# Will this change to a Trainium2 kernel pass its check?

The kernel runs 3 model parts in a row (pe, gru, lumina) on the 8 cores of one Trainium2 chip. It is written with Tile and Bass and kept as a source tree under src/, which a build step joins into one file. The check builds it, runs it in the instruction-level simulator with the race detector on, and compares the outputs with a reference. The source before the change passes.

## The change

~~~diff
--- a/src/pe/attention.py
+++ b/src/pe/attention.py
@@ -1,6 +1,5 @@
 from concourse import mybir
 from src.common import attend
-from src.common.warm import warm
 from src.pe import config as c
 AF = mybir.ActivationFunctionType
 BLOCKS = (512, 768, 1024, 0, 256)
@@ -18,10 +17,8 @@
     b, i, (at, w) = p // 6, p % 6 // 3, CHUNKS[p % 3]
     u = use(p)
     s.mx.wait(nc.tensor, u - 1)
-    if p == 0:
-        s.ht.wait(nc.tensor, 10)
-        s.qb.wait(nc.tensor, 6)
-        s.vv.wait(nc.tensor, 5)
+    s.ht.wait(nc.tensor, 10)
+    s.qb.wait(nc.tensor, 5)
     s.ro.wait(nc.tensor, 12 if b else 10)
     q = slice(128 * tile(b, i), 128 * tile(b, i) + 128)
     for h, x in enumerate(AB):
@@ -58,6 +55,8 @@
     s.ex.wait(nc.tensor, n - 1)
     if n == 0:
         s.t1.wait(nc.tensor, 6)
+        s.qb.wait(nc.tensor, 6)
+        s.vv.wait(nc.tensor, 5)
         s.fr.wait(nc.tensor, 6)
     q = slice(BLOCKS[b], BLOCKS[b] + Q)
     for kt in range(2):
@@ -103,10 +102,7 @@
         s.nd.up(attend.weigh(nc, out, cut(ps), cut(rc)))
 def programs(nc, a, t, k, s):
     n_blocks = len(BLOCKS)
-    pairs = iter(range(6 * n_blocks))
-    for _ in range(6):
-        score_pair(nc, a, t, s, next(pairs))
-        warm(nc, a, t, 3)
+    pairs = iter(range(6, 6 * n_blocks))
     turn_maxima(nc, a, t, k, s, 0)
     scores(nc, a, t, s, 0)
     for n in range(PER * n_blocks):
@@ -126,7 +122,9 @@
         if n % PER == PER - 1:
             invert(nc, a, t, s, n // PER)
     for b in range(n_blocks):
-        for p in range(6 * b, 6 * b + 6):
+        if b == 0:
+            negate(nc, t, s, 0)
+        for p in range(6 * b, 6 * b + 6) if b else ():
             max_pair(nc, a, t, s, p)
             if p % 6 == 3:
                 negate(nc, t, s, 2 * b)
--- a/src/pe/front.py
+++ b/src/pe/front.py
@@ -3,10 +3,11 @@
 from src.lumina import load as l_load
 from src.pe import attention, ln_a, load, proj, qkv
 from src.pe import config as c
-PE = """H12 T0 H3 T1 H2 B K0 T2 Q0 T3 V0 c0 c1 T4 c2 V1 c3 T5 c4 c5 K1 k0 T6 Q1 q0 T7 V2 k1 T8 q1 V3 T9 K2 Q2
-        k2 V4 q2"""
-ACT = "W T0 T1 B K0 D0 T2 Q0 D1 T3 V0 c0 c1 T4 c2 V1 c3 T5 c4 c5 K1 T6 Q1 T7 V2 T8 V3 T9 K2 Q2 V4"
-DVE = "S0 G0 S1 N0 G1 A W S2 N1 G2 S3 N2 G3 S4 N3 G4 S5 N4 G5 S6 N5 G6 S7 N6 G7 S8 N7 G8 S9 N8 G9 k0 q0 N9 k1 q1 k2 q2"
+PE = """H12 T0 H3 T1 H2 B K0 T2 Q0 T3 V0 c0 c1 T4 c2 c3 T5 c4 c5 K1 k0 T6 Q1 q0 T7 V1 k1 T8 q1 T9 K2 k2
+        P0 V2 P1 V3 P2 Q2 P3 V4 q2 P4 H2 P5 H2"""
+ACT = "W T0 T1 B K0 D0 T2 Q0 D1 T3 V0 c0 c1 T4 c2 c3 T5 c4 c5 K1 T6 Q1 T7 V1 T8 T9 K2 V2 V3 Q2 V4"
+DVE = """S0 G0 S1 N0 G1 A W S2 N1 G2 S3 N2 G3 S4 N3 G4 S5 N4 G5 S6 N5 G6 S7 N6 G7 S8 N7 G8 S9 N8 G9 k0 q0 N9 k1 q1 k2
+         M0 M1 M2 M3 q2 M4 M5"""
 UNIT = {"K": lambda g: 2 * g, "Q": lambda g: 2 * g + 1}
 def steps(order):
     for step in order.split():
@@ -32,6 +33,8 @@
                 warm(nc, a, t, i, 6)
             elif op == "c":
                 qkv.table_block(nc, a, t, k, s, i)
+            elif op == "P":
+                attention.score_pair(nc, a, t, s, i)
             elif op == "V":
                 qkv.values(nc, a, t, s, i)
             elif op in "KQ":
@@ -60,6 +63,8 @@
                 ln_a.aggregate(nc, t, s, i)
             elif op == "N":
                 ln_a.normalize(nc, t, s, i)
+            elif op == "M":
+                attention.max_pair(nc, a, t, s, i)
             elif op == "A":
                 ln_a.gain(nc, t, s, stream, tk)
             elif op == "W":
~~~

## Review

The diff moves score_pair and max_pair for pairs 0 to 5 from src/pe/attention.py into the orders of src/pe/front.py and lowers the qb wait from 6 to 5. What do score_pair, max_pair and negate wait on and write in src/pe/attention.py before the change?

~~~text
$ cat -n src/pe/attention.py | sed -n '1,80p'
1	from concourse import mybir
2	from src.common import attend
3	from src.common.warm import warm
4	from src.pe import config as c
5	AF = mybir.ActivationFunctionType
6	BLOCKS = (512, 768, 1024, 0, 256)
7	Q, PER = 256, 5
8	CHUNKS = ((0, 512), (512, 512), (1024, 256))
9	SPREAD = ((1, 0), (1, 0), (1, 1), (1, 1), (0, 0))
10	AB = ("A", "B")
11	def head(h):
12	    return slice(64 * h, 64 * h + 64)
13	def tile(b, i):
14	    return BLOCKS[b] // 128 + i
15	def use(p):
16	    return 2 * p + p // 6
17	def score_pair(nc, a, t, s, p):
18	    b, i, (at, w) = p // 6, p % 6 // 3, CHUNKS[p % 3]
19	    u = use(p)
20	    s.mx.wait(nc.tensor, u - 1)
21	    if p == 0:
22	        s.ht.wait(nc.tensor, 10)
23	        s.qb.wait(nc.tensor, 6)
24	        s.vv.wait(nc.tensor, 5)
25	    s.ro.wait(nc.tensor, 12 if b else 10)
26	    q = slice(128 * tile(b, i), 128 * tile(b, i) + 128)
27	    for h, x in enumerate(AB):
28	        last = nc.tensor.matmul(a.bank((u + h) % 3, w), lhsT=t["Q" + x][head(h), q], rhs=t["K" + x][head(h), at : at + w], start=True, stop=True)
29	    s.s.up(last)
30	def max_pair(nc, a, t, s, p):
31	    s.s.wait(nc.vector, p + 1)
32	    i = p // 3
33	    for h in range(2):
34	        s.mx.up(attend.maxima(nc, a.bank((use(p) + h) % 3, CHUNKS[p % 3][1]), t["mx"][:, i % 2, h, p % 3 : p % 3 + 1]))
35	def negate(nc, t, s, i):
36	    s.mx.wait(nc.vector, use(3 * i + 2) + 2)
37	    s.nm.up(attend.negate(nc, t["mx"][:, i % 2, :, :], t["nmx"][:, tile(i // 2, i % 2), :]))
38	def turn_maxima(nc, a, t, k, s, b):
39	    u = use(6 * b + 5) + 2
40	    s.mx.wait(nc.tensor, u - 2)
41	    s.nm.wait(nc.tensor, 2 * b + 2)
42	    for i in range(2):
43	        for h in range(2):
44	            row = slice(64 - 64 * h, 65 - 64 * h)
45	            last = nc.tensor.transpose(a.bank_bf(u % 3, 128, rows=row, at=128 * i), t["nmx"][:, tile(b, i), h : h + 1], k.ident)
46	    s.nt.up(last)
47	def store_maxima(nc, a, t, s, b):
48	    u = use(6 * b + 5) + 2
49	    s.nt.wait(nc.vector, b + 1)
50	    s.fr.wait(nc.vector, 6)
51	    for h, x in enumerate(AB):
52	        row = slice(64 - 64 * h, 65 - 64 * h)
53	        last = nc.vector.tensor_copy(t["Q" + x][row, BLOCKS[b] : BLOCKS[b] + Q], a.bank_bf(u % 3, 256, rows=row))
54	    s.mx.up(last)
55	def scores(nc, a, t, s, n):
56	    b, pair = n // PER, 4 + 2 * (n % 2)
57	    s.mx.wait(nc.tensor, use(6 * b + 5) + 3)
58	    s.ex.wait(nc.tensor, n - 1)
59	    if n == 0:
60	        s.t1.wait(nc.tensor, 6)
61	        s.fr.wait(nc.tensor, 6)
62	    q = slice(BLOCKS[b], BLOCKS[b] + Q)
63	    for kt in range(2):
64	        j = 2 * (n % PER) + kt
65	        for h, x in enumerate(AB):
66	            last = nc.tensor.matmul(a.bank(pair + h, Q, at=Q * kt), lhsT=t["K" + x][:, 128 * j : 128 * j + 128], rhs=t["Q" + x][:, q], start=True, stop=True)
67	    s.st2.up(last)
68	def exponentials(nc, a, t, s, n):
69	    s.st2.wait(nc.scalar, n + 1)
70	    s.po.wait(nc.scalar, n - 2)
71	    s.ex.up(nc.scalar.activation(t["PT"][:, n % 3, :], a.bank(4 + 2 * (n % 2), 1024), AF.Exp, scale=c.SCALE))
72	def weigh(nc, a, t, s, n):
73	    b = n // PER
74	    s.ex.wait(nc.tensor, n + 1)
75	    if n % PER == 0:
76	        s.nd.wait(nc.tensor, 2 * b)
77	    for kt in range(2):
78	        j = 2 * (n % PER) + kt
79	        for h in range(2):
80	            last = nc.tensor.matmul(a.bank(3, Q, at=Q * h), lhsT=t["V"][:, j, 64 * h : 64 * h + 128], rhs=t["PT"][:, n % 3, 512 * h + Q * kt : 512 * h + Q * kt + Q],
~~~

score_pair writes banks (u + h) % 3, so 0 to 2, and waits on mx, ht, qb, vv and ro; scores uses banks 4 to 7. The front now interleaves pairs with V and Q steps. In which order does src/pe/front.py, named by the diff, run these steps?

~~~text
$ cat -n src/pe/front.py | sed -n '1,80p'
1	from src.common.sems import sems
2	from src.common.warm import warm
3	from src.lumina import load as l_load
4	from src.pe import attention, ln_a, load, proj, qkv
5	from src.pe import config as c
6	PE = """H12 T0 H3 T1 H2 B K0 T2 Q0 T3 V0 c0 c1 T4 c2 V1 c3 T5 c4 c5 K1 k0 T6 Q1 q0 T7 V2 k1 T8 q1 V3 T9 K2 Q2
7	        k2 V4 q2"""
8	ACT = "W T0 T1 B K0 D0 T2 Q0 D1 T3 V0 c0 c1 T4 c2 V1 c3 T5 c4 c5 K1 T6 Q1 T7 V2 T8 V3 T9 K2 Q2 V4"
9	DVE = "S0 G0 S1 N0 G1 A W S2 N1 G2 S3 N2 G3 S4 N3 G4 S5 N4 G5 S6 N5 G6 S7 N6 G7 S8 N7 G8 S9 N8 G9 k0 q0 N9 k1 q1 k2 q2"
10	UNIT = {"K": lambda g: 2 * g, "Q": lambda g: 2 * g + 1}
11	def steps(order):
12	    for step in order.split():
13	        yield step[0], int(step[1:] or 0)
14	def section(tc, a, t, k, ins, stream):
15	    nc = tc.nc
16	    s = sems(tc, "pf", "vt vec bm be ws st ag ve rs hr tr ht cd ct cs pj qb rt t1 qc ro fr pv vv s mx nm nt st2 ex po ln rc nd pp wo fin")
17	    done = {}
18	    a.used.clear()
19	    with tc.tile_critical(name="pe_front", done=done):
20	        tk = load.first(nc, t, ins, stream)
21	        nc.scalar.preload_act_table_set("natural_log_exp_and_others")
22	        tk |= load.second(nc, t, ins, stream, tk)
23	        for i in range(c.TILES):
24	            ln_a.rstd(nc, t, k, s, i)
25	        qkv.frame(nc, t, s)
26	        for op, i in steps(PE):
27	            if op == "T":
28	                ln_a.transpose(nc, a, t, k, s, i)
29	            elif op == "B":
30	                ln_a.biases(nc, a, t, s, stream, tk)
31	            elif op == "H":
32	                warm(nc, a, t, i, 6)
33	            elif op == "c":
34	                qkv.table_block(nc, a, t, k, s, i)
35	            elif op == "V":
36	                qkv.values(nc, a, t, s, i)
37	            elif op in "KQ":
38	                qkv.project(nc, a, t, s, UNIT[op](i))
39	            else:
40	                qkv.rotate(nc, a, t, k, s, UNIT[op.upper()](i))
41	        for op, i in steps(ACT):
42	            if op == "D":
43	                qkv.duplicate(nc, t, s, stream, tk, i)
44	            elif op == "W":
45	                ln_a.scale_weights(nc, t, s, stream, tk, nc.scalar, range(3))
46	            elif op == "T":
47	                ln_a.evacuate(nc, a, t, s, i)
48	            elif op == "B":
49	                ln_a.store_biases(nc, a, t, s, stream, tk)
50	            elif op == "c":
51	                qkv.store_block(nc, a, t, s, i)
52	            elif op == "V":
53	                qkv.store_values(nc, a, t, s, i)
54	            else:
55	                qkv.add_bias(nc, a, t, s, UNIT[op](i))
56	        for op, i in steps(DVE):
57	            if op == "S":
58	                ln_a.stats(nc, t, s, stream, tk, i)
59	            elif op == "G":
60	                ln_a.aggregate(nc, t, s, i)
61	            elif op == "N":
62	                ln_a.normalize(nc, t, s, i)
63	            elif op == "A":
64	                ln_a.gain(nc, t, s, stream, tk)
65	            elif op == "W":
66	                ln_a.scale_weights(nc, t, s, stream, tk, nc.vector, range(3, 8))
67	            else:
68	                qkv.combine(nc, a, t, s, UNIT[op.upper()](i))
69	        attention.programs(nc, a, t, k, s)
70	        s.vv.wait(nc.sync, 5)
71	        s.ro.wait(nc.sync, 12)
72	        tk["w_down"] = load.down(nc, t, ins, stream, 1)
73	        tk |= l_load.modulation(nc, t, ins, stream)
74	        proj.fold_scale(nc, t, s, stream, tk)
75	        for eng in (nc.vector, nc.scalar, nc.tensor, nc.gpsimd):
76	            s.fin.up(eng.drain(fusable=True))
77	        done[(s.fin.sem, 4)] = a.touched()
78	    return tk
~~~

front.py lines 26 to 68 show that each engine runs its own order, but not the waits or banks inside the steps; warm at line 32 receives 6. Hazards named: banks 0 to 7 shared between pairs, qkv steps and H2 warm-ups; Q2 columns read unwritten; the counts qb, vv and ro; engine order. Which definitions, waits and banks does src/pe/qkv.py hold, the module imported at line 4?

~~~text
$ grep -rnE 'def |\.wait\(|\.up\(|bank|^[A-Z]' src/pe/qkv.py
4:AF = mybir.ActivationFunctionType
5:ALU = mybir.AluOpType
6:def unit(m):
9:def frame(nc, t, s):
10:    s.rs.wait(nc.gpsimd, c.TILES)
13:        s.fr.wait(nc.gpsimd, s.fr.n)
14:        s.fr.up(nc.gpsimd.memset(t[name][rows, :], value))
15:def duplicate(nc, t, s, stream, tk, j):
19:        s.cd.up(rope.duplicate(nc, t["csrow"], t["csdup"], c.TILES, j, h))
20:def block(x):
22:def table_block(nc, a, t, k, s, x):
24:    s.cd.wait(nc.tensor, 2 * j + 2)
25:    s.cs.wait(nc.tensor, x - 1)
27:        last = rope.transpose(nc, t["csdup"], j, tile + n, w, n, k.ident, a.bank(4 + x % 2, 128 * w))
28:    s.ct.up(last)
29:def store_block(nc, a, t, s, x):
31:    s.ct.wait(nc.scalar, x + 1)
32:    s.cs.up(nc.scalar.copy(t[("cosT", "sinT")[j]][:, at : at + 128 * w], a.bank(4 + x % 2, 128 * w)))
33:def project(nc, a, t, s, m):
35:    s.ws.wait(nc.tensor, 8)
36:    s.ht.wait(nc.tensor, (at + n) // 128)
37:    s.qb.wait(nc.tensor, m - 1)
38:    ps = a.bank(2 + m % 2, n)
41:    s.pj.up(last)
42:def add_bias(nc, a, t, s, m):
44:    s.be.wait(nc.scalar, 2)
45:    s.pj.wait(nc.scalar, m + 1)
46:    s.qb.up(nc.scalar.activation(t["qk0"][:, col, at : at + n], a.bank(2 + m % 2, n), AF.Identity, bias=t["beff"][:, col : col + 1]))
47:def rotate(nc, a, t, k, s, m):
49:    s.qb.wait(nc.tensor, m + 1)
50:    s.cs.wait(nc.tensor, 6)
51:    s.t1.wait(nc.tensor, m - 1)
52:    s.rt.up(nc.tensor.matmul(a.bank(4 + m % 2, n), lhsT=k.rot, rhs=t["qk0"][:, col, at : at + n], start=True, stop=True))
53:def combine(nc, a, t, s, m):
57:    s.cs.wait(nc.vector, 6)
58:    s.rt.wait(nc.vector, m + 1)
59:    s.t1.up(nc.vector.tensor_tensor(out=tmp, in0=a.bank(4 + m % 2, n), in1=t["sinT"][:, cols], op=ALU.mult))
60:    s.qc.up(nc.vector.tensor_tensor(out=q, in0=q, in1=t["cosT"][:, cols], op=ALU.mult))
61:    s.qc.wait(nc.vector, m + 1)
64:        s.ro.up(nc.vector.tensor_tensor(out=t[name][rows, cols], in0=q[rows], in1=tmp[rows], op=ALU.add))
(50 lines in all)
~~~

project uses bank 2 + m % 2 and waits qb m - 1; rotate and table blocks use banks 4 and 5; combine raises ro. The grep listed no column ranges for unit, and its output did not reach values. Which columns does unit give, and which banks and vv waits do values and store_values, called in front.py lines 36 and 53, have?

~~~text
$ cat -n src/pe/qkv.py | sed -n '1,80p'
1	from concourse import mybir
2	from src.common import rope
3	from src.pe import config as c
4	AF = mybir.ActivationFunctionType
5	ALU = mybir.AluOpType
6	def unit(m):
7	    at, n = c.GROUPS[m // 2]
8	    return (0 if m % 2 else 1), at, n, ("QA", "QB") if m % 2 else ("KA", "KB")
9	def frame(nc, t, s):
10	    s.rs.wait(nc.gpsimd, c.TILES)
11	    jobs = [(name, slice(half, half + 64), 0.0) for name, half in (("QA", 64), ("QB", 0), ("KA", 64), ("KB", 0))]
12	    for name, rows, value in jobs + [("KA", slice(64, 65), 1.0), ("KB", slice(0, 1), 1.0)]:
13	        s.fr.wait(nc.gpsimd, s.fr.n)
14	        s.fr.up(nc.gpsimd.memset(t[name][rows, :], value))
15	def duplicate(nc, t, s, stream, tk, j):
16	    for ticket in tk["cs"][3 * j : 3 * j + 3]:
17	        stream.need(nc.scalar, ticket)
18	    for h in range(2):
19	        s.cd.up(rope.duplicate(nc, t["csrow"], t["csdup"], c.TILES, j, h))
20	def block(x):
21	    return x // 3, *((0, 4, 0), (512, 4, 4), (1024, 2, 8))[x % 3]
22	def table_block(nc, a, t, k, s, x):
23	    j, at, w, tile = block(x)
24	    s.cd.wait(nc.tensor, 2 * j + 2)
25	    s.cs.wait(nc.tensor, x - 1)
26	    for n in range(w):
27	        last = rope.transpose(nc, t["csdup"], j, tile + n, w, n, k.ident, a.bank(4 + x % 2, 128 * w))
28	    s.ct.up(last)
29	def store_block(nc, a, t, s, x):
30	    j, at, w, _ = block(x)
31	    s.ct.wait(nc.scalar, x + 1)
32	    s.cs.up(nc.scalar.copy(t[("cosT", "sinT")[j]][:, at : at + 128 * w], a.bank(4 + x % 2, 128 * w)))
33	def project(nc, a, t, s, m):
34	    col, at, n, _ = unit(m)
35	    s.ws.wait(nc.tensor, 8)
36	    s.ht.wait(nc.tensor, (at + n) // 128)
37	    s.qb.wait(nc.tensor, m - 1)
38	    ps = a.bank(2 + m % 2, n)
39	    for ch in range(c.K):
40	        last = nc.tensor.matmul(ps, lhsT=t["wqkv"][:, col, ch, :], rhs=t["hT"][:, ch, at : at + n], start=ch == 0, stop=ch == c.K - 1)
41	    s.pj.up(last)
42	def add_bias(nc, a, t, s, m):
43	    col, at, n, _ = unit(m)
44	    s.be.wait(nc.scalar, 2)
45	    s.pj.wait(nc.scalar, m + 1)
46	    s.qb.up(nc.scalar.activation(t["qk0"][:, col, at : at + n], a.bank(2 + m % 2, n), AF.Identity, bias=t["beff"][:, col : col + 1]))
47	def rotate(nc, a, t, k, s, m):
48	    col, at, n, _ = unit(m)
49	    s.qb.wait(nc.tensor, m + 1)
50	    s.cs.wait(nc.tensor, 6)
51	    s.t1.wait(nc.tensor, m - 1)
52	    s.rt.up(nc.tensor.matmul(a.bank(4 + m % 2, n), lhsT=k.rot, rhs=t["qk0"][:, col, at : at + n], start=True, stop=True))
53	def combine(nc, a, t, s, m):
54	    col, at, n, names = unit(m)
55	    cols = slice(at, at + n)
56	    q, tmp = t["qk0"][:, col, cols], t["rope_tmp"][:, m % 2, 0:n]
57	    s.cs.wait(nc.vector, 6)
58	    s.rt.wait(nc.vector, m + 1)
59	    s.t1.up(nc.vector.tensor_tensor(out=tmp, in0=a.bank(4 + m % 2, n), in1=t["sinT"][:, cols], op=ALU.mult))
60	    s.qc.up(nc.vector.tensor_tensor(out=q, in0=q, in1=t["cosT"][:, cols], op=ALU.mult))
61	    s.qc.wait(nc.vector, m + 1)
62	    for h, name in enumerate(names):
63	        rows = slice(64 * h, 64 * h + 64)
64	        s.ro.up(nc.vector.tensor_tensor(out=t[name][rows, cols], in0=q[rows], in1=tmp[rows], op=ALU.add))
65	def values(nc, a, t, s, v):
66	    s.ws.wait(nc.tensor, 8)
67	    s.ht.wait(nc.tensor, 2 * v + 2)
68	    s.be.wait(nc.tensor, 3)
69	    s.vv.wait(nc.tensor, v - 1)
70	    for i in range(2):
71	        ps = a.bank(6 + v % 2, 128, at=128 * i)
72	        for ch in range(c.K):
73	            nc.tensor.matmul(ps, lhsT=t["hT"][:, ch, 128 * (2 * v + i) : 128 * (2 * v + i) + 128], rhs=t["wqkv"][:, 2, ch, :], start=ch == 0, stop=False)
74	        last = nc.tensor.matmul(ps, lhsT=t["ones"][0:1, :], rhs=t["bvrow"][:, :], start=False, stop=True)
75	    s.pv.up(last)
76	def store_values(nc, a, t, s, v):
77	    s.pv.wait(nc.scalar, v + 1)
78	    out = t["V"][:, 2 * v : 2 * v + 2, :].rearrange("p n (x d) -> p n x d", x=3)[:, :, 0::2, :]
79	    s.vv.up(nc.scalar.copy(out, a.bank(6 + v % 2, 256).rearrange("p (n x d) -> p n x d", n=2, x=2)))
~~~

values writes bank 6 + v % 2, so V4 lies in bank 6, 128 columns at 128 * i, 256 in all; store_values copies it on nc.scalar and then raises vv. P4 waits mx, ht, qb 5 and ro, none on vv. Does warm, called with 6 at front.py line 32, write the same bank, and which other callers does it have?

~~~text
$ grep -rnE 'warm\(|import.*warm|def bank|def touched|"hT"|GROUPS =' src
src/pe/config.py:9:GROUPS = ((0, 256), (256, 512), (768, 512))
src/pe/front.py:2:from src.common.warm import warm
src/pe/front.py:32:                warm(nc, a, t, i, 6)
src/pe/plan.py:4:    "hT": ("A", 20480, (128, 8, 1280), BF),
src/pe/ln_a.py:63:    s.ht.up(nc.scalar.copy(t["hT"][:, :, 128 * i : 128 * i + 128], ps))
src/pe/attention.py:3:from src.common.warm import warm
src/pe/attention.py:109:        warm(nc, a, t, 3)
src/pe/qkv.py:40:        last = nc.tensor.matmul(ps, lhsT=t["wqkv"][:, col, ch, :], rhs=t["hT"][:, ch, at : at + n], start=ch == 0, stop=ch == c.K - 1)
src/pe/qkv.py:73:            nc.tensor.matmul(ps, lhsT=t["hT"][:, ch, 128 * (2 * v + i) : 128 * (2 * v + i) + 128], rhs=t["wqkv"][:, 2, ch, :], start=ch == 0, stop=False)
src/common/warm.py:1:def warm(nc, a, t, n, bank=7, times=4):
src/common/arena.py:34:    def bank(self, i, cols=BANK, rows=slice(0, 128), at=0):
src/common/arena.py:39:    def bank_bf(self, i, cols=2 * BANK, rows=slice(0, 128), at=0):
src/common/arena.py:47:    def touched(self, *but):
~~~

The diff moves the vv wait to scores, so V4's copy in nc.scalar is no longer awaited before the pairs. What is the body of warm in src/common/warm.py, whose path the import at line 3 of attention.py names, and does it wait on anything?

~~~text
$ grep -rnE . src/common/warm.py
1:def warm(nc, a, t, n, bank=7, times=4):
2:    ones = t["ones"][:, :].unsqueeze(1).broadcast_to([128, times, 128])
3:    for _ in range(n):
4:        last = nc.tensor.matmul(a.bank(bank, 128 * times).rearrange("p (n c) -> p n c", n=times), lhsT=t["ones"][:, :], rhs=ones, start=True, stop=True)
5:    return last
~~~

warm does not wait and its matmul writes all 512 columns of the chosen bank, so H2 after P4 writes bank 6, where V4 was left for store_values. GROUPS gives Q1 256 to 767, so Q of block 0 is ready at ro 10. How do the engine loops in programs of src/pe/attention.py, the last hunks of its part of the diff, order negate and what follows?

~~~text
$ cat -n src/pe/attention.py | sed -n '80,150p'
80	            last = nc.tensor.matmul(a.bank(3, Q, at=Q * h), lhsT=t["V"][:, j, 64 * h : 64 * h + 128], rhs=t["PT"][:, n % 3, 512 * h + Q * kt : 512 * h + Q * kt + Q],
81	                                    start=j == 0 and h == 0, stop=j == c.TILES - 1, skip_group_check=True)
82	    s.po.up(last)
83	def invert(nc, a, t, s, b):
84	    s.po.wait(nc.scalar, PER * b + PER)
85	    s.nd.wait(nc.scalar, 2 * b - 2)
86	    rc = t["rc"][:, b % 2, :]
87	    for h in range(2):
88	        s.ln.up(attend.log_sums(nc, a.bank(3, Q, rows=head(1 - h), at=Q * h), rc[head(h)]))
89	    s.ln.wait(nc.scalar, 2 * b + 2)
90	    s.rc.up(attend.inverse(nc, rc))
91	def divide(nc, a, t, s, b):
92	    s.rc.wait(nc.vector, b + 1)
93	    at = BLOCKS[b]
94	    for h in range(2):
95	        ps, rc = a.bank(3, Q, rows=head(h), at=Q * h), t["rc"][head(h), b % 2, :]
96	        if at < c.FIRST:
97	            out = t["send_e"][head(h), at // 64 : at // 64 + 4, :]
98	            cut = lambda x: x.rearrange("p (r i) -> p r i", r=4)
99	        else:
100	            step = (at - c.FIRST) // 128
101	            out = t["send_g"][head(h), :, :].rearrange("p r (t i) -> p t r i", t=6)[:, step : step + 2, :, :]
102	            cut = lambda x: x.rearrange("p (t r i) -> p t r i", t=2, r=8)
103	        s.nd.up(attend.weigh(nc, out, cut(ps), cut(rc)))
104	def programs(nc, a, t, k, s):
105	    n_blocks = len(BLOCKS)
106	    pairs = iter(range(6 * n_blocks))
107	    for _ in range(6):
108	        score_pair(nc, a, t, s, next(pairs))
109	        warm(nc, a, t, 3)
110	    turn_maxima(nc, a, t, k, s, 0)
111	    scores(nc, a, t, s, 0)
112	    for n in range(PER * n_blocks):
113	        b, (before, behind) = n // PER, SPREAD[n % PER]
114	        if (n + 1) % PER:
115	            scores(nc, a, t, s, n + 1)
116	        if b + 1 < n_blocks and before:
117	            score_pair(nc, a, t, s, next(pairs))
118	        weigh(nc, a, t, s, n)
119	        if b + 1 < n_blocks and behind:
120	            score_pair(nc, a, t, s, next(pairs))
121	        if n % PER == PER - 1 and b + 1 < n_blocks:
122	            turn_maxima(nc, a, t, k, s, b + 1)
123	            scores(nc, a, t, s, n + 1)
124	    for n in range(PER * n_blocks):
125	        exponentials(nc, a, t, s, n)
126	        if n % PER == PER - 1:
127	            invert(nc, a, t, s, n // PER)
128	    for b in range(n_blocks):
129	        for p in range(6 * b, 6 * b + 6):
130	            max_pair(nc, a, t, s, p)
131	            if p % 6 == 3:
132	                negate(nc, t, s, 2 * b)
133	        negate(nc, t, s, 2 * b + 1)
134	        store_maxima(nc, a, t, s, b)
135	        if b:
136	            divide(nc, a, t, s, b - 1)
137	    divide(nc, a, t, s, n_blocks - 1)
~~~

Whether pairs may write banks 0 to 2 depends on who held them before, for instance transpose and evacuate, whose ht count score_pair awaits. The grep of src pointed to src/pe/ln_a.py line 63 for ht. Which banks do the steps around that line use, and which counts do they raise?

~~~text
$ cat -n src/pe/ln_a.py | sed -n '28,100p'
28	def scale_weights(nc, t, s, stream, tk, eng, chunks):
29	    s.vec.wait(eng, 1)
30	    for ticket in tk["w"]:
31	        stream.need(eng, ticket)
32	    for ch in chunks:
33	        out, w, g = t["wqkv"][:, :, ch, :], t["wraw"][:, :, ch, :], t["gain"][:, ch : ch + 1]
34	        if eng is nc.scalar:
35	            s.ws.up(eng.activation(out, w, AF.Copy, scale=g))
36	        else:
37	            s.ws.up(eng.tensor_scalar(out, w, g, None, ALU.mult))
38	def stats(nc, t, s, stream, tk, i):
39	    stream.need(nc.vector, tk["x", i])
40	    raw = t["raw"][:, i % 2, :]
41	    for j in range(2):
42	        s.st.up(nc.vector.bn_stats(out=raw[:, 6 * j : 6 * j + 6], in_=t["x"][:, i, 512 * j : 512 * j + 512]))
43	def aggregate(nc, t, s, i):
44	    s.st.wait(nc.vector, 2 * i + 2)
45	    s.ag.up(nc.vector.bn_aggr(out=t["mv"][:, i, :], in_=t["raw"][:, i % 2, :]))
46	def rstd(nc, t, k, s, i):
47	    s.ag.wait(nc.gpsimd, i + 1)
48	    s.rs.up(norm.rstd(nc, t["mv"][:, i, 1:2], t["rs"][:, i : i + 1], k.mhalf[:, 0:1], c.EPS, s.ve))
49	def normalize(nc, t, s, i):
50	    s.rs.wait(nc.vector, i + 1)
51	    s.tr.wait(nc.vector, i - 2)
52	    s.hr.up(norm.normalize(nc, t[f"hrow{i % 3}"][:, :], t["x"][:, i, :], t["mv"][:, i, 0:1], t["rs"][:, i : i + 1]))
53	def transpose(nc, a, t, k, s, i):
54	    s.hr.wait(nc.tensor, i + 1)
55	    s.ht.wait(nc.tensor, i - 1)
56	    ps, h = a.bank_bf(i % 2), t[f"hrow{i % 3}"]
57	    for ch in range(c.K):
58	        last = nc.tensor.transpose(ps[:, 128 * ch : 128 * ch + 128], h[:, ch :: c.K], k.ident)
59	    s.tr.up(last)
60	def evacuate(nc, a, t, s, i):
61	    s.tr.wait(nc.scalar, i + 1)
62	    ps = a.bank_bf(i % 2).rearrange("p (c r) -> p c r", c=c.K)
63	    s.ht.up(nc.scalar.copy(t["hT"][:, :, 128 * i : 128 * i + 128], ps))
~~~

The bank addresses and the record of touched memory come from src/common/arena.py, where the grep of src found bank at line 34 and touched at line 47. Does bank 6 of 512 columns lie on the same bytes as the 256 columns of V4, and does bank itself add any wait?

~~~text
$ cat -n src/common/arena.py | sed -n '1,62p'
1	from concourse import mybir
2	BF = mybir.dt.bfloat16
3	F32 = mybir.dt.float32
4	SIZE = {BF: 2, F32: 4}
5	REGIONS = {"A": (0, 65536), "B": (65536, 65536), "C": (131072, 16384), "D": (147456, 65344)}
6	TOTAL = 212800
7	BANK = 512
8	class Tensors(dict):
9	    def __init__(self, used):
10	        super().__init__()
11	        self.used = used
12	    def __getitem__(self, name):
13	        self.used.add(name)
14	        return super().__getitem__(name)
15	class Arena:
16	    def __init__(self, nc):
17	        self.nc = nc
18	        base = -(-nc.sbuf_base // 32) * 32
19	        self.slab = nc.alloc_sbuf_tensor("arena_slab", [128, TOTAL], mybir.dt.uint8)
20	        self.base = base
21	        self.pairs = [nc.alloc_psum_tensor(f"banks{2 * i}{2 * i + 1}", [128, 2 * BANK], F32) for i in range(4)]
22	        self.used = set()
23	        self.t = Tensors(self.used)
24	    def place(self, plan):
25	        for name, (region, offset, shape, dtype) in plan.items():
26	            start, room = REGIONS[region]
27	            size = SIZE[dtype]
28	            for n in shape[1:]:
29	                size *= n
30	            assert offset % 32 == 0 and offset + size <= room, (name, offset, size, room)
31	            assert name not in self.t, name
32	            self.t[name] = self.nc.alloc_sbuf_tensor_at(name, list(shape), dtype, offset=self.base + start + offset)
33	        return self.t
34	    def bank(self, i, cols=BANK, rows=slice(0, 128), at=0):
35	        start = BANK * (i % 2) + at
36	        assert start + cols <= 2 * BANK
37	        self.used.add(i // 2)
38	        return self.pairs[i // 2][rows, start : start + cols]
39	    def bank_bf(self, i, cols=2 * BANK, rows=slice(0, 128), at=0):
40	        return self.bank(i, cols // 2, rows, at // 2).bitcast(BF)
41	    def whole(self, *names):
42	        out = []
43	        for n in names:
44	            x = self.pairs[n] if isinstance(n, int) else dict.__getitem__(self.t, n)
45	            out.append(x[tuple(slice(None) for _ in x.shape)])
46	        return out
47	    def touched(self, *but):
48	        names = [n for n in self.used if n not in but]
49	        return self.whole(*sorted(names, key=str))
~~~

Banks 6 and 7 form one PSUM tensor; a 512-column write at bank 6 covers V4's 256 columns, and bank adds no wait. M0 to M3 now write mx before combine of unit 5. The grep of src named src/pe/plan.py for hT: do mx, nmx, rope_tmp, sinT, qk0, QA, KA, ones share bytes there?

~~~text
$ grep -rnE '"(mx|nmx|rope_tmp|sinT|cosT|qk0|QA|QB|KA|KB|V|ones|PT|bvrow|beff|rc|x|hT|wqkv)"' src/pe/plan.py
3:    "x": ("A", 0, (128, 10, 1024), BF),
4:    "hT": ("A", 20480, (128, 8, 1280), BF),
6:    "wqkv": ("A", 47104, (128, 3, 8, 128), BF),
10:    "qk0": ("A", 57344, (128, 2, 1280), BF),
22:    "beff": ("D", 3648, (128, 4), F32),
24:    "mx": ("D", 3776, (128, 2, 2, 3), F32),
26:    "cosT": ("D", 4096, (128, 1280), BF),
27:    "sinT": ("D", 6656, (128, 1280), BF),
28:    "QA": ("D", 9216, (128, 1280), BF),
29:    "QB": ("D", 11776, (128, 1280), BF),
30:    "KA": ("D", 28160, (128, 1280), BF),
31:    "KB": ("D", 61440, (128, 1280), BF),
32:    "V": ("D", 14336, (128, 10, 192), BF),
33:    "bvrow": ("D", 18176, (1, 128), BF),
35:    "rope_tmp": ("D", 32768, (128, 2, 512), BF),
36:    "PT": ("D", 19456, (128, 3, 1024), BF),
37:    "nmx": ("D", 25600, (128, 10, 2), BF),
38:    "rc": ("D", 30720, (128, 2, 256), F32),
50:    "ones": ("D", 64000, (128, 128), BF),
~~~

Pair banks 0 and 1 are settled by src/pe/ln_a.py lines 53 to 63: evacuate copies them and raises ht, and score_pair awaits ht 10. Whether an unordered write of bank 6 is reported depends on the detector. How does the simulator part of lib/concourse describe race detection?

~~~text
$ grep -rnE '[Rr]ace.?([Dd]etect|[Cc]ondition|[Cc]heck)|detect_race|happens.before' lib/concourse
(library or docs, not printed)
~~~

The new waits in attention.py leave vv 5 to scores at n == 0, after H2. A remaining question in src is who else waits on vv, qb, pv or mx and could order nc.tensor behind the copy of V4. Which lines of src/pe wait on them or raise them?

~~~text
$ grep -rnE 's\.(vv|qb|pv|mx|be|t1|rt)\.' src/pe
src/pe/front.py:70:        s.vv.wait(nc.sync, 5)
src/pe/ln_a.py:26:        s.be.up(nc.scalar.activation(t["beff"][:, m : m + 1], a.bank(7, 1, at=m), AF.Identity, bias=t["bqk"][:, m : m + 1]))
src/pe/ln_a.py:27:    s.be.up(nc.scalar.copy(t["bvrow"][:, :], a.bank(7, 128, rows=slice(0, 1), at=64)))
src/pe/attention.py:20:    s.mx.wait(nc.tensor, u - 1)
src/pe/attention.py:23:        s.qb.wait(nc.tensor, 6)
src/pe/attention.py:24:        s.vv.wait(nc.tensor, 5)
src/pe/attention.py:34:        s.mx.up(attend.maxima(nc, a.bank((use(p) + h) % 3, CHUNKS[p % 3][1]), t["mx"][:, i % 2, h, p % 3 : p % 3 + 1]))
src/pe/attention.py:36:    s.mx.wait(nc.vector, use(3 * i + 2) + 2)
src/pe/attention.py:40:    s.mx.wait(nc.tensor, u - 2)
src/pe/attention.py:54:    s.mx.up(last)
src/pe/attention.py:57:    s.mx.wait(nc.tensor, use(6 * b + 5) + 3)
src/pe/attention.py:60:        s.t1.wait(nc.tensor, 6)
src/pe/qkv.py:37:    s.qb.wait(nc.tensor, m - 1)
src/pe/qkv.py:44:    s.be.wait(nc.scalar, 2)
src/pe/qkv.py:46:    s.qb.up(nc.scalar.activation(t["qk0"][:, col, at : at + n], a.bank(2 + m % 2, n), AF.Identity, bias=t["beff"][:, col : col + 1]))
src/pe/qkv.py:49:    s.qb.wait(nc.tensor, m + 1)
src/pe/qkv.py:51:    s.t1.wait(nc.tensor, m - 1)
src/pe/qkv.py:52:    s.rt.up(nc.tensor.matmul(a.bank(4 + m % 2, n), lhsT=k.rot, rhs=t["qk0"][:, col, at : at + n], start=True, stop=True))
src/pe/qkv.py:58:    s.rt.wait(nc.vector, m + 1)
src/pe/qkv.py:59:    s.t1.up(nc.vector.tensor_tensor(out=tmp, in0=a.bank(4 + m % 2, n), in1=t["sinT"][:, cols], op=ALU.mult))
src/pe/qkv.py:68:    s.be.wait(nc.tensor, 3)
src/pe/qkv.py:69:    s.vv.wait(nc.tensor, v - 1)
src/pe/qkv.py:75:    s.pv.up(last)
src/pe/qkv.py:77:    s.pv.wait(nc.scalar, v + 1)
src/pe/qkv.py:79:    s.vv.up(nc.scalar.copy(out, a.bank(6 + v % 2, 256).rearrange("p (n x d) -> p n x d", n=2, x=2)))
~~~

The src/pe grep answered: nc.tensor waits on vv at attention.py line 24 and qkv.py line 69, the latter v - 1, so V4 waits for count 3. The lib grep showed a detector raising races, in bass.py on by default. attention.py line 132 then 133 puts negate(0) before negate(1), and the diff keeps that order. Still open: full occupancy of plan.py beside mx. Does the check report an access conflict in bank 6?

## Verdict

1. The change puts pairs 0 to 5 into the front, drops three-matmul warm-ups in bank 7, adds H2 warm-ups after P4 and P5, and moves vv 5 to scores at n == 0.
2. Pair banks are closed: pairs use banks 0 to 2. Banks 0 and 1 are freed by ht 10 (ln_a.py 54 to 63), bank 2 by qb 5, since K2 is unit 4 (qkv.py 38, 46). Q2 uses bank 3; scores awaits qb 6.
3. Operands are closed: k0, q0, k1, q1, k2 raise ro by two each, 10. Block 0 needs Q columns 512 to 767; GROUPS puts them in Q1. Later blocks wait for ro 12.
4. Order is closed: P3 needs mx 5, which M2 raises; k2 needs qb 5; M0 to M3 need s 1 to 4. Moving negate(0) after M5 only delays it.
5. Bank 6 fires. V4 (v = 4) leaves its result in bank 6, and nc.scalar copies it before raising vv 5 (qkv.py 71, 77 to 79). On nc.tensor follow q2 (qb 6, raised before V4's copy in the ACT order), P4 (mx 7, from M3) and H2. warm.py waits on nothing and writes all 512 columns of bank 6. Before, the vv 5 wait at p == 0 preceded the pair warm-ups; now it comes after H2. Nothing orders the copy's read before the write.
6. Open but light: other neighbours of mx in plan.py.

Forecast: data race.

## The check

~~~text
tile_stack_pe_gru_lumina.py: 40 modules, 1527 lines
E   concourse.bass_interp.WorkerRaceCondition: Worker process crashed during simulation: 1 (exit code 1), 2 (exit code 1), 3 (exit code 1), 4 (exit code 1), 5 (exit code 1), 6 (exit code 1), 7 (exit code 1), 8 (exit code 1)
E   Worker 1 raised bass_rust.PsumBankConflict: PSUM bank conflict (core 0): PE WRITE(banks67) and the earlier Activation READ(banks67) both use PSUM bank 6, partitions 0-31, and nothing orders them: the earlier instruction is Activation instruction #43 and engine PE is only synchronized with Activation instructions through #42. Two engines may not access one 2048-byte PSUM bank within the same 32-partition quadrant at the same time, reads included and whether or not their bytes overlap (here partitions 0-127 on Activation and 0-127 on PE): the bank is one single-ported RAM per partition and the hardware does not arbitrate. On trn2 the NEFF runs to completion and NRT reports TRAINIUM_NC_ERROR_TYPE_PSUM_COLLISION (NRT_EXEC_COMPLETED_WITH_ERR, code 1004), a colliding read can return corrupted data and a colliding Activation or DVE write is mostly dropped; measured for every pairing of a PE write, an Activation read or write and a DVE read or write in one block, clean across quadrants and across banks. Order the two with a semaphore wait, or put them on different banks. (neuron-cc's sch
E   Prior Instruction I-738 : ACT TensorCopy wait:S[pf_pv]>=5 out=[dt.bfloat16@timed_kernel/V_137_set+1536:[[1920, 128], [192, 2], [128, 2], [1, 64]]] in=[dt.float32@banks67_set:[[1024, 128], [1, 256]]]  update:S[pf_vv]++1 layer=timed_kernel
E   Current Instruction I-654 :  PE Matmult out=[dt.float32@banks67_set:[[1024, 128], [1, 512]]] in=[dt.bfloat16@timed_kernel/ones_155_set:[[128, 128], [0, 4], [1, 128]], dt.bfloat16@timed_kernel/ones_155_set:[[128, 128], [1, 128]]] start_tensor_calc=True stop_tensor_calc=True tile_size=(128, 128) tile_position=(0, 0)  layer=timed_kernel
E   Prior READ AP: PhysicalAccessPattern(ap=[[1024, 128], [1, 256]], offset=0, dtype=dt.float32, dynamic_ap_info=None, memref='banks67', memsetref='banks67_set', shape_register=None, bass_ap=None)
E   Current WRITE AP: PhysicalAccessPattern(ap=[[1024, 128], [1, 512]], offset=0, dtype=dt.float32, dynamic_ap_info=None, memref='banks67', memsetref='banks67_set', shape_register=None, bass_ap=None)
E   Prior Instruction Traceback:
E     File "test_sim_stack_pe_gru_lumina.py", line 1161, in test_tile_stack_pe_gru_lumina
E       _rtest()
E     File "test_sim_stack_pe_gru_lumina.py", line 867, in test_tile_stack_pe_gru_lumina
E       _ret = tile_stack_pe_gru_lumina_kernel(tc, ins, outs)
E     File "src/main.py:8, in tile_stack_pe_gru_lumina_kernel
E       schedule__run(tc, ins, outs)
E     File "src/schedule.py:32, in schedule__run
E       tk = pe_front__section(tc, a, t, k, ins, stream)
E     File "src/pe/front.py:56, in pe_front__section
E       pe_qkv__store_values(nc, a, t, s, i)
E     File "src/pe/qkv.py:79, in pe_qkv__store_values
E       s.vv.up(nc.scalar.copy(out, a.bank(6 + v % 2, 256).rearrange("p (n x d) -> p n x d", n=2, x=2)))
E   Current Instruction Traceback:
E     File "test_sim_stack_pe_gru_lumina.py", line 1161, in test_tile_stack_pe_gru_lumina
E       _rtest()
E     File "test_sim_stack_pe_gru_lumina.py", line 867, in test_tile_stack_pe_gru_lumina
E       _ret = tile_stack_pe_gru_lumina_kernel(tc, ins, outs)
E     File "src/main.py:8, in tile_stack_pe_gru_lumina_kernel
E       schedule__run(tc, ins, outs)
E     File "src/schedule.py:32, in schedule__run
E       tk = pe_front__section(tc, a, t, k, ins, stream)
E     File "src/pe/front.py:33, in pe_front__section
E       common_warm__warm(nc, a, t, i, 6)
E     File "src/common/warm.py:4, in common_warm__warm
E       last = nc.tensor.matmul(a.bank(bank, 128 * times).rearrange("p (n c) -> p n c", n=times), lhsT=t["ones"][:, :], rhs=ones, start=True, stop=True)
E   (The other workers' errors are in this exception's `raised`, and on stderr.)
1 failed
~~~

## Finding the cause

The output confirms the conflict: the PE warm-up write of bank 6 meets the ACT read of V4, and PE is synchronised with Activation through #42 while the copy is #43. Bank 3 may be free once q2 has awaited qb 6. Which lines of src/pe use a bank, in and before the front, so that bank 3 can be judged?

~~~text
$ grep -rnE 'bank(_bf)?\(' src/pe
src/pe/proj.py:27:                last = nc.tensor.matmul(a.bank(n, rows=slice(0, 96)), lhsT=t["recv_g"][:, ch, :], rhs=t["w_o"][:, ch, 512 * n : 512 * n + 512], start=ch == 0, stop=ch == 7)
src/pe/proj.py:32:                last = nc.tensor.matmul(a.bank(2, rows=slice(64 * n, 64 * n + 64)), lhsT=t["recv_e"][:, ch, :], rhs=t["w_o"][:, ch, 512 * n : 512 * n + 512], start=ch == 0, stop=ch == 7)
src/pe/proj.py:39:    s.xa.up(nc.vector.tensor_tensor(out=xb, in0=a.bank(n if own == "g" else 2, rows=rows), in1=xb, op=ALU.add))
src/pe/mlp.py:19:    ps = a.bank(UP_BANKS[m % 4], 160)
src/pe/mlp.py:25:    s.ge.up(nc.scalar.activation(t["hid"][:, m, :], a.bank(UP_BANKS[m % 4], 160), AF.Gelu_apprx_tanh, bias=t["vec"][:, 16 + m : 17 + m]))
src/pe/mlp.py:32:        last = nc.tensor.matmul(a.bank(2 + n, rows=slice(0, 96)), lhsT=t["hid"][:, m, 0:96], rhs=t["w_down"][:, m, 512 * n : 512 * n + 512], start=i == 0, stop=i == M - 1)
src/pe/mlp.py:37:        last = nc.tensor.matmul(a.bank(6, rows=slice(64 * n, 64 * n + 64)), lhsT=t["hid"][:, m, 96:160], rhs=t["w_down"][:, m, 512 * n : 512 * n + 512], start=i == 0, stop=i == M - 1)
src/pe/mlp.py:45:    s.fy.up(nc.vector.tensor_tensor(out=tmp, in0=a.bank(2 + n if own == "g" else 6, rows=rows), in1=bc(t, own, 2)[:, cols], op=ALU.mult))
src/pe/ln_m.py:11:    s.vt.up(nc.tensor.transpose(a.bank_bf(3, 48, at=64), t["vrow"][:, :], k.ident[0:48, 0:48]))
src/pe/ln_m.py:14:    s.vec.up(nc.scalar.copy(t["vec"][:, :], a.bank_bf(3, 48, at=64)))
src/pe/ln_m.py:32:    s.fm.up(norm.fold_mix(nc, a.bank(3, 2), k.mix2, mv(t, "e")))
src/pe/ln_m.py:35:    s.fo.up(nc.vector.tensor_copy(mv(t, "e"), a.bank(3, 2)))
src/pe/ln_m.py:52:            ps = a.bank_bf(4 + ch // 5, 96, at=128 * (ch % 5))
src/pe/ln_m.py:60:            last = nc.tensor.transpose(a.bank_bf(3 - j // 2, 128, at=128 * (j % 2)), h[:, 128 * j : 128 * j + 128], k.ident)
src/pe/ln_m.py:75:            scale(nc, t, s, eng, ch, t["h2T"][:, ch, 0:96], a.bank_bf(4 + ch // 5, 96, at=128 * (ch % 5)))
src/pe/ln_m.py:80:                scale(nc, t, s, eng, 4 * f + j, t["h2T"][:, 4 * f + j, 96:160], a.bank_bf(3 - j // 2, 64, at=128 * (j % 2) + 64 * f))
src/pe/ln_a.py:16:            pe.matmul(a.bank(7, 1, at=m), lhsT=t["wraw"][:, m, ch, :], rhs=b_a[:, ch : ch + 1], start=ch == 0, stop=ch == c.K - 1)
src/pe/ln_a.py:17:    row = a.bank(7, 128, rows=slice(0, 1), at=64)
src/pe/ln_a.py:26:        s.be.up(nc.scalar.activation(t["beff"][:, m : m + 1], a.bank(7, 1, at=m), AF.Identity, bias=t["bqk"][:, m : m + 1]))
src/pe/ln_a.py:27:    s.be.up(nc.scalar.copy(t["bvrow"][:, :], a.bank(7, 128, rows=slice(0, 1), at=64)))
src/pe/ln_a.py:56:    ps, h = a.bank_bf(i % 2), t[f"hrow{i % 3}"]
src/pe/ln_a.py:62:    ps = a.bank_bf(i % 2).rearrange("p (c r) -> p c r", c=c.K)
src/pe/attention.py:25:        last = nc.tensor.matmul(a.bank((u + h) % 3, w), lhsT=t["Q" + x][head(h), q], rhs=t["K" + x][head(h), at : at + w], start=True, stop=True)
src/pe/attention.py:31:        s.mx.up(attend.maxima(nc, a.bank((use(p) + h) % 3, CHUNKS[p % 3][1]), t["mx"][:, i % 2, h, p % 3 : p % 3 + 1]))
src/pe/attention.py:42:            last = nc.tensor.transpose(a.bank_bf(u % 3, 128, rows=row, at=128 * i), t["nmx"][:, tile(b, i), h : h + 1], k.ident)
src/pe/attention.py:50:        last = nc.vector.tensor_copy(t["Q" + x][row, BLOCKS[b] : BLOCKS[b] + Q], a.bank_bf(u % 3, 256, rows=row))
src/pe/attention.py:65:            last = nc.tensor.matmul(a.bank(pair + h, Q, at=Q * kt), lhsT=t["K" + x][:, 128 * j : 128 * j + 128], rhs=t["Q" + x][:, q], start=True, stop=True)
src/pe/attention.py:70:    s.ex.up(nc.scalar.activation(t["PT"][:, n % 3, :], a.bank(4 + 2 * (n % 2), 1024), AF.Exp, scale=c.SCALE))
src/pe/attention.py:79:            last = nc.tensor.matmul(a.bank(3, Q, at=Q * h), lhsT=t["V"][:, j, 64 * h : 64 * h + 128], rhs=t["PT"][:, n % 3, 512 * h + Q * kt : 512 * h + Q * kt + Q],
src/pe/attention.py:87:        s.ln.up(attend.log_sums(nc, a.bank(3, Q, rows=head(1 - h), at=Q * h), rc[head(h)]))
src/pe/attention.py:94:        ps, rc = a.bank(3, Q, rows=head(h), at=Q * h), t["rc"][head(h), b % 2, :]
src/pe/qkv.py:27:        last = rope.transpose(nc, t["csdup"], j, tile + n, w, n, k.ident, a.bank(4 + x % 2, 128 * w))
src/pe/qkv.py:32:    s.cs.up(nc.scalar.copy(t[("cosT", "sinT")[j]][:, at : at + 128 * w], a.bank(4 + x % 2, 128 * w)))
src/pe/qkv.py:38:    ps = a.bank(2 + m % 2, n)
src/pe/qkv.py:46:    s.qb.up(nc.scalar.activation(t["qk0"][:, col, at : at + n], a.bank(2 + m % 2, n), AF.Identity, bias=t["beff"][:, col : col + 1]))
src/pe/qkv.py:52:    s.rt.up(nc.tensor.matmul(a.bank(4 + m % 2, n), lhsT=k.rot, rhs=t["qk0"][:, col, at : at + n], start=True, stop=True))
src/pe/qkv.py:59:    s.t1.up(nc.vector.tensor_tensor(out=tmp, in0=a.bank(4 + m % 2, n), in1=t["sinT"][:, cols], op=ALU.mult))
src/pe/qkv.py:71:        ps = a.bank(6 + v % 2, 128, at=128 * i)
src/pe/qkv.py:79:    s.vv.up(nc.scalar.copy(out, a.bank(6 + v % 2, 256).rearrange("p (n x d) -> p n x d", n=2, x=2)))
~~~

The neighbours of mx in src/pe/plan.py stayed open because the earlier grep selected names. M0 to M3 now write mx earlier, ahead of combine of unit 5. Which entries does plan.py place in region D, and does one share the bytes at offset 3776?

~~~text
$ grep -rnE '\("D"' src/pe/plan.py
9:    "hrow2": ("D", 30720, (128, 1024), BF),
15:    "csdup": ("D", 19456, (128, 2, 10, 128), BF),
16:    "vec": ("D", 3136, (128, 48), F32),
17:    "gain": ("D", 3328, (128, 8), F32),
18:    "bqk": ("D", 3872, (128, 2), BF),
19:    "gb_a": ("D", 3424, (128, 2, 8), BF),
20:    "mv": ("D", 3456, (128, 16, 2), F32),
21:    "rs": ("D", 3584, (128, 16), F32),
22:    "beff": ("D", 3648, (128, 4), F32),
23:    "raw": ("D", 3680, (128, 2, 12), F32),
24:    "mx": ("D", 3776, (128, 2, 2, 3), F32),
25:    "tiny": ("D", 3840, (128, 4), F32),
26:    "cosT": ("D", 4096, (128, 1280), BF),
27:    "sinT": ("D", 6656, (128, 1280), BF),
28:    "QA": ("D", 9216, (128, 1280), BF),
29:    "QB": ("D", 11776, (128, 1280), BF),
30:    "KA": ("D", 28160, (128, 1280), BF),
31:    "KB": ("D", 61440, (128, 1280), BF),
32:    "V": ("D", 14336, (128, 10, 192), BF),
33:    "bvrow": ("D", 18176, (1, 128), BF),
34:    "bvraw": ("D", 18432, (1, 128), BF),
35:    "rope_tmp": ("D", 32768, (128, 2, 512), BF),
36:    "PT": ("D", 19456, (128, 3, 1024), BF),
37:    "nmx": ("D", 25600, (128, 10, 2), BF),
38:    "rc": ("D", 30720, (128, 2, 256), F32),
39:    "send_g": ("D", 34816, (128, 8, 96), BF),
40:    "send_e": ("D", 36352, (128, 8, 64), BF),
41:    "recv_g": ("D", 37376, (128, 8, 96), BF),
42:    "recv_e": ("D", 38912, (128, 8, 64), BF),
43:    "xo_g": ("D", 39936, (96, 1024), BF),
44:    "xo_e": ("D", 41984, (128, 512), BF),
45:    "bc_g": ("D", 43008, (128, 4, 1024), BF),
46:    "bc_e": ("D", 51200, (128, 4, 512), BF),
47:    "xb_g": ("D", 55296, (96, 1024), F32),
48:    "xb_e": ("D", 59392, (128, 512), F32),
49:    "h2T": ("D", 61440, (128, 8, 160), BF),
50:    "ones": ("D", 64000, (128, 128), BF),
51:    "vrow": ("D", 64256, (48, 128), BF),
52:    "hid": ("D", 4096, (128, 32, 160), BF),
53:    "bb_g": ("D", 19456, (96, 1024), F32),
(45 lines in all)
~~~

The traceback enters the front from src/schedule.py line 32. Early H12 runs first on nc.tensor, so a bank held by an earlier section would matter. What does src/schedule.py run before line 32?

~~~text
$ grep -rnE . src/schedule.py
1:from src.common import exchange
2:from src.common.arena import BF, Arena
3:from src.common.consts import Consts
4:from src.common.stream import Stream
5:from src.gru import drive, recur
6:from src.gru import load as gru_load
7:from src.gru import out as gru_out
8:from src.gru.plan import PLAN as GRU_PLAN
9:from src.lumina import attention as l_attention
10:from src.lumina import fold, ln, mod
11:from src.lumina import load as l_load
12:from src.lumina import mlp as l_mlp
13:from src.lumina import out as l_out
14:from src.lumina import proj as l_proj
15:from src.lumina import qkv as l_qkv
16:from src.lumina.plan import EARLY as LUMINA_EARLY
17:from src.lumina.plan import PLAN as LUMINA_PLAN
18:from src.pe import back, front, load
19:from src.pe import out as pe_out
20:from src.pe.plan import PLAN as PE_PLAN
21:def run(tc, ins, outs):
22:    nc = tc.nc
23:    pid = nc.sync.partition_id()
24:    a = Arena(nc)
25:    k = Consts(tc, a)
26:    t = a.place(PE_PLAN)
27:    a.place(LUMINA_EARLY)
28:    nc.vector.memset(t["ones"][:, :], 1.0)
29:    nc.vector.memset(t["V"][:, :, 64:128], 1.0)
30:    k.early(nc)
31:    stream = Stream(tc)
32:    tk = front.section(tc, a, t, k, ins, stream)
33:    tc.no_sync_barrier()
34:    load.own_rows(nc, t, ins, pid)
35:    k.late(nc)
36:    exchange.scatter(tc, [(t["recv_g"][:, :, :], t["send_g"][:, :, :]), (t["recv_e"][:, :, :], t["send_e"][:, :, :])])
37:    back.section(tc, a, t, k, ins, stream, tk)
38:    flat = mod.gather(tc, t)
39:    pe_out.send(tc, t, outs[0])
40:    gru_layer(tc, a, k, t, ins, outs)
(83 lines in all)
~~~

ln_m.py lines 11 and 14 use bank 3 for vec, but front.py does not import ln_m, so that copy does not rule bank 3 out. mx ends at 3824, before tiny at 3840, and raw ends at 3776. Bank 7, warm's default, is another candidate, with biases and values among its users in the front. How do biases and store_biases use it?

~~~text
$ cat -n src/pe/ln_a.py | sed -n '1,28p'
1	from concourse import mybir
2	from src.common import norm
3	from src.pe import config as c
4	AF = mybir.ActivationFunctionType
5	ALU = mybir.AluOpType
6	def gain(nc, t, s, stream, tk):
7	    stream.need(nc.vector, tk["gb"][0])
8	    s.vec.up(nc.vector.tensor_copy(t["gain"][:, :], t["gb_a"][:, 0, :]))
9	def biases(nc, a, t, s, stream, tk):
10	    pe = nc.tensor
11	    for ticket in [tk["gb"][1]] + tk["w"] + [tk["bv"]]:
12	        stream.need(pe, ticket)
13	    b_a = t["gb_a"][:, 1, :]
14	    for m in range(2):
15	        for ch in range(c.K):
16	            pe.matmul(a.bank(7, 1, at=m), lhsT=t["wraw"][:, m, ch, :], rhs=b_a[:, ch : ch + 1], start=ch == 0, stop=ch == c.K - 1)
17	    row = a.bank(7, 128, rows=slice(0, 1), at=64)
18	    for ch in range(c.K):
19	        pe.matmul(row, lhsT=b_a[:, ch : ch + 1], rhs=t["wraw"][:, 2, ch, :], start=ch == 0, stop=False)
20	    s.bm.up(pe.matmul(row, lhsT=t["ones"][0:1, 0:1], rhs=t["bvraw"][:, :], start=False, stop=True))
21	def store_biases(nc, a, t, s, stream, tk):
22	    for ticket in tk["bqk"]:
23	        stream.need(nc.scalar, ticket)
24	    s.bm.wait(nc.scalar, 1)
25	    for m in range(2):
26	        s.be.up(nc.scalar.activation(t["beff"][:, m : m + 1], a.bank(7, 1, at=m), AF.Identity, bias=t["bqk"][:, m : m + 1]))
27	    s.be.up(nc.scalar.copy(t["bvrow"][:, :], a.bank(7, 128, rows=slice(0, 1), at=64)))
28	def scale_weights(nc, t, s, stream, tk, eng, chunks):
~~~

src/schedule.py shows Consts and k.early before the front, so constants could use PSUM before H12. Does any line of src/common put a tensor in a bank of the arena?

~~~text
$ grep -rnE 'bank|psum|pairs|def early|def late' src/common
src/common/warm.py:1:def warm(nc, a, t, n, bank=7, times=4):
src/common/warm.py:4:        last = nc.tensor.matmul(a.bank(bank, 128 * times).rearrange("p (n c) -> p n c", n=times), lhsT=t["ones"][:, :], rhs=ones, start=True, stop=True)
src/common/arena.py:21:        self.pairs = [nc.alloc_psum_tensor(f"banks{2 * i}{2 * i + 1}", [128, 2 * BANK], F32) for i in range(4)]
src/common/arena.py:34:    def bank(self, i, cols=BANK, rows=slice(0, 128), at=0):
src/common/arena.py:38:        return self.pairs[i // 2][rows, start : start + cols]
src/common/arena.py:39:    def bank_bf(self, i, cols=2 * BANK, rows=slice(0, 128), at=0):
src/common/arena.py:40:        return self.bank(i, cols // 2, rows, at // 2).bitcast(BF)
src/common/arena.py:44:            x = self.pairs[n] if isinstance(n, int) else dict.__getitem__(self.t, n)
src/common/consts.py:31:    def early(self, nc):
src/common/consts.py:35:    def late(self, nc):
src/common/exchange.py:2:def scatter(tc, pairs, pattern="R p S f -> S p R f"):
src/common/exchange.py:3:    with tc.collective(replica_groups=ALL, shared_outs=[r for r, _ in pairs], sems=len(pairs)) as cc:
src/common/exchange.py:4:        for (recv, send), sem in zip(pairs, cc.sems):
~~~

The front calls load.first and load.second ahead of the step orders at lines 20 and 22. Which lines of src/pe/load.py issue work on nc.tensor or call ln_m, so that early users of PSUM are complete?

~~~text
$ grep -rnE 'nc\.tensor|ln_m|psum|bank|^def |\.pe\b' src/pe/load.py
3:from src.pe import config as c
6:def first(nc, t, ins, stream):
20:def own_rows(nc, t, ins, pid):
26:def second(nc, t, ins, stream, tk):
41:def down(nc, t, ins, stream, part):
~~~

ln_a.py lines 16 to 20 put biases in bank 7 on nc.tensor, after the early warm-ups; in src/common the grep shows calls of bank only in arena and warm, and load.py shows none. Bank 7's late holder is V3, copied ahead of Q2 on ACT, so q2's qb 6 covers it. Does bank 7, warm's default, cure the conflict?

The message names a PSUM bank conflict on bank 6: the PE matmul of warm (front.py line 33) writes 512 columns while the ACT copy of store_values (qkv.py line 79, wait pf_pv >= 5, so V4) reads 256 columns. PE is synchronised with Activation through #42, and the copy is #43. The new PE order ends V4 q2 P4 H2 P5 H2. q2 waits for qb 6, raised by Q2's add_bias, which the ACT order puts just before V4; P4 waits for M3. warm waits for nothing. The change moved vv 5 from score_pair to scores at n == 0, behind both H2 steps, and added H2 with bank 6. Bank 7 last held V3, whose copy stands before Q2 in the ACT order and is therefore covered by qb 6.

~~~diff
--- a/src/pe/front.py
+++ b/src/pe/front.py
@@ -30,7 +30,7 @@
             elif op == "B":
                 ln_a.biases(nc, a, t, s, stream, tk)
             elif op == "H":
-                warm(nc, a, t, i, 6)
+                warm(nc, a, t, i)
             elif op == "c":
                 qkv.table_block(nc, a, t, k, s, i)
             elif op == "P":
~~~

The check likely passes. Early warm-ups write bank 7 before biases on the same engine, late ones write it after qb 6 has covered the copy of V3, and scores for n = 1 follows on nc.tensor. Bank 6 then keeps V4 until vv 5.

~~~text
tile_stack_pe_gru_lumina.py: 40 modules, 1527 lines
Relative error of output 0 in the simulator: 3.135e-03
Relative error of output 1 in the simulator: 4.352e-03
Relative error of output 2 in the simulator: 4.836e-03
1 passed
~~~

## Why

In the changed src/pe/front.py, the PE order ends V4 q2 P4 H2 P5 H2. values leaves V4 in bank 6; store_values in src/pe/qkv.py copies it on ACT and then raises vv to 5. The late H2 warm-ups write all 512 columns of bank 6, while the vv 5 wait stands behind them, in scores. q2 awaits qb 6, which Q2's add_bias raises just before that copy. The failing run named these two accesses in a PsumBankConflict, with PE synchronized through Activation #42 and the copy #43. With every H step in bank 7, whose V3 copy precedes Q2 on ACT, the check passed.

In these versions, warm-ups into the bank of an earlier V step held where PE had awaited a count raised on ACT by or after that step's copy, and failed where it had not.

Read before the verdict: src/pe/attention.py:1-80, src/pe/front.py:1-80, src/pe/qkv.py:1-80, src/pe/attention.py:80-150, src/pe/ln_a.py:28-100, src/common/arena.py:1-62.
